# Will this change to a Trainium2 kernel pass its check?

The kernel runs 3 model parts in a row (sdxl, openelm, qwen317) on the 8 cores of one Trainium2 chip. It is written with Tile and Bass and kept as a source tree under src/, which a build step joins into one file. The check builds it, runs it in the instruction-level simulator with the race detector on, and compares the outputs with a reference. The source before the change passes.

## The change

~~~diff
--- a/src/openelm/plan.py
+++ b/src/openelm/plan.py
@@ -55,7 +55,7 @@
     *[use(f"o_h2T_all{half}", "x_e", [8, 192], "s_red1", ("o_ffn0", "q_in")[half], 1536 * half) for half in range(2)],
     use("o_part_all0", "x_a", [8, 384], "o_in", "o_red0"),
     use("o_part_all1", "x_d", [8, 384], "o_wo", "q_ffn"),
-    use("o_y_all0", "x_b", [8, 384], "q_in", "end"),
+    use("o_y_all0", "x_b", [8, 384], "q_ffn", "end"),
     use("o_y_all1", "x_e", [8, 384], "q_ffn", "end"),
 ]
 
--- a/src/schedule.py
+++ b/src/schedule.py
@@ -85,7 +85,8 @@
     resume(k, "s_red1")
     k.arena.set_banks(tr=(0, 1), mm=(2, 3, 6), bg=(4, 5), wide=(6, 3), acc=(7,), stat=(7,), warm=(7,))
     k.filler.add(ffn.background(k, 0, "bg"))
-    k.filler.take(5)
+    k.filler.take(4)
+    warm(k, 1)
     ffn.reduce(k, 1, y1)
     ffn.send_out(k, 1)
 def openelm(k):
@@ -103,19 +104,19 @@
     o_attn.attend(k)
     at(k, "o_wo")
     o_attn.project(k)
-    k.filler.drain()
+    k.filler.take(3)
     k.nc.gpsimd.memset(k.tile("s_y_all0")[:, 0, 0:1], 0.0)
-    ffn.send_parts(k, 0)
+    ffn.send_part(k, 0, 0)
     k.exchange.settle(2)
     warm(k, 2)
     resume(k, "o_ffn0")
     o_ffn.critical(k, 0, "mm")
-    k.exchange.settle(3)
+    k.filler.drain()
+    ffn.send_part(k, 0, 1)
+    k.exchange.settle(2)
     k.stream.gate(k.exchange.gates())
-    ffn.reduce(k, 0)
-    ffn.send_out(k, 0)
     k.filler.add(o_ffn.background(k, 1, "bg"))
-    k.filler.take(4)
+    k.filler.take(3)
     y1 = o_ffn.begin(k, 0, "wide")
     at(k, "o_red0")
     o_ffn.total(k, 0, y1)
@@ -123,13 +124,14 @@
     q_inputs.run(k, y1)
     k.exchange.settle()
     k.stream.gate(k.exchange.gates(early=True))
-    k.filler.drain()
-    o_ffn.send_parts(k, 1)
+    ffn.reduce(k, 0)
+    k.filler.take(3)
+    ffn.send_out(k, 0)
 def qwen(k):
     at(k, "q_ffn")
     k.arena.set_banks(tr=(0, 1), mm=(2, 3, 6, 7), bg=(4, 5), wide=(0, 1), warm=(4,))
     ffn.store(k, 0)
-    q_ffn.run(k, lambda: None, lambda: k.exchange.to_first("o_y_all0", k.tile("o_y0")[0:64]))
+    q_ffn.run(k, lambda: (k.filler.drain(), o_ffn.send_parts(k, 1)), lambda: k.exchange.to_first("o_y_all0", k.tile("o_y0")[0:64]))
     o_ffn.store(k, 0)
     y2 = q_ffn.begin(k)
     y1 = o_ffn.begin(k, 1, "bg")
--- a/src/sdxl/ffn.py
+++ b/src/sdxl/ffn.py
@@ -37,12 +37,13 @@
     firsts = [hidden(k, 1, half) for half in range(2)]
     parts = [(k.tile(f"s_part1{half}"), half, down(k, 1, half)) for half in range(2)]
     pipeline.mlp(k, banks, [k.whole(n) for n in dict.fromkeys(names)], k.tile("s_hid1"), [k.tile(f"s_act{n}") for n in range(5)], firsts, parts)
-    send_parts(k, 1)
+    for half in range(2):
+        send_part(k, 1, half)
     k.exchange.settle()
-def send_parts(k, par):
-    for half, name in enumerate((f"s_part_all{par}", f"s_part_all{par}:1")):
-        dst = k.tile(f"s_part_all{par}")[64 * half : 64 * half + 64, :, :]
-        k.exchange.scatter(name, k.tile(f"s_part{par}{half}")[:], "R (S q) j c -> S (j q) R c", dst=dst, critical=par == 1)
+def send_part(k, par, half):
+    name = (f"s_part_all{par}", f"s_part_all{par}:1")[half]
+    dst = k.tile(f"s_part_all{par}")[64 * half : 64 * half + 64, :, :]
+    k.exchange.scatter(name, k.tile(f"s_part{par}{half}")[:], "R (S q) j c -> S (j q) R c", dst=dst, critical=par == 1)
 def begin(k, par, group, more=True):
     ps, x2, row = k.bank(group, [P, cfg.QUARTER]), k.tile("s_x2"), bias_row(k, "sdxl_b_down")
     for jj in range(2):
--- a/src/sdxl/oproj.py
+++ b/src/sdxl/oproj.py
@@ -3,7 +3,7 @@
 from src.common.norms import layer_norm_pair
 from src.common.order import warm
 from src.common.rows import affine, halves, project, strides, turned
-from src.common.vectors import LISTS, column, turn
+from src.common.vectors import column
 from src.sdxl import config as cfg
 def row_banks(k):
     return [k.bank("row", [P, 320])[:] for _ in range(2)]
@@ -17,7 +17,7 @@
     for c, out in enumerate(outs):
         chain(nc, out, ((place[:, r % 2, c, :], got[:, r, :]) for r in range(8)), first=False)
     h2, h2T = k.tile("s_h2"), k.tile("s_h2T")
-    layer_norm_pair(k, halves(h2), outs, cfg.EPS, "s_ln2", lambda: warm(k, 3), lambda: [*map(lambda which: turn(k, which), LISTS), warm(k, 3)], True)
+    layer_norm_pair(k, halves(h2), outs, cfg.EPS, "s_ln2", lambda: warm(k, 3), lambda: warm(k, 6), True)
     for out, ps in zip(halves(x1), outs):
         nc.scalar.copy(out, ps)
     view, tmp = (lambda t: t[:].rearrange("p m (j i) -> p m j i", j=2)), k.tile("s_ln2_t")
--- a/src/sdxl/plan.py
+++ b/src/sdxl/plan.py
@@ -18,9 +18,9 @@
     region("vectors_rows", [128], BF16, "start", "s_oproj"),
     region("vectors3_rows", [384], BF16, "start", "s_oproj"),
     region("vectors5_rows", [640], BF16, "start", "s_oproj"),
-    region("vectors", [11], F32, "s_oproj", "q_in"),
-    region("vectors3", [15], F32, "s_oproj", "q_in"),
-    region("vectors5", [40], F32, "s_oproj", "s_ln3"),
+    region("vectors", [11], F32, "s_attn", "q_in"),
+    region("vectors3", [15], F32, "s_attn", "q_in"),
+    region("vectors5", [40], F32, "s_attn", "s_ln3"),
     region("bias_rows", [3, 1280], BF16, "start", "q_in"),
     region("group_sums", [3, 128], F32, "start", "end"),
     region("sums_tmp", [64], F32, "start", "start"),
@@ -39,7 +39,7 @@
     *[region(f"s_wcq{j}{part}", [2 + part, 1280], BF16, "start", "s_cq", ("s_attn", "s_oproj")[j * part]) for j in range(2) for part in range(2)],
     *[region(f"s_wco{j}{part}", [2 + part, 1280], BF16, "s_attn", "s_co", "s_oproj") for j in range(2) for part in range(2)],
     *[region(f"s_w{n}{j}", [5, 640], BF16, "s_oproj", "o_wo") for n in ("gate", "up") for j in range(2)],
-    *[region(f"s_wdown{n}", [3 - n, 1280], BF16, "s_cq", "o_wo", ("s_cq", "s_ffn1")[n]) for n in range(2)],
+    *[region(f"s_wdown{n}", [3 - n, 1280], BF16, "s_cq", "o_ffn0", ("s_cq", "s_ffn1")[n]) for n in range(2)],
 ]
 WORK = [
     *[region(f"s_xt{t}", [1280], BF16, "start", "s_ln1") for t in range(2)],
@@ -80,11 +80,11 @@
     *[region(f"s_h3T{n}", [10, 32 if n == "0" else 16], BF16, "s_ln3", "s_red1") for n in ("10", "11", "0")],
     *[region(f"s_act{n}", [256], BF16, "s_ffn1", "o_wo") for n in range(5)],
     region("s_hid1", [5, 256], BF16, "s_ffn1", "s_ffn1"),
-    region("s_hid0", [5, 256], BF16, "s_red1", "o_wo"),
+    region("s_hid0", [5, 256], BF16, "s_red1", "o_ffn0"),
     *[region(f"s_part1{half}", [4, 320], BF16, "s_ffn1", "o_qkv") for half in range(2)],
     *[region(f"s_part0{half}", [4, 320], BF16, "s_red1", "q_in") for half in range(2)],
     region("s_y1", [320], BF16, "s_red1", "o_red0"),
-    region("s_begun0", [320], F32, "s_ln3", "o_red0"),
+    region("s_begun0", [320], F32, "s_ln3", "q_in"),
     region("s_y0", [320], BF16, "o_ffn0", "q_ffn"),
 ]
 BUFFERS = [region(name, [n], BF16, "start", "end") for name, n in (("x_a", 3072), ("x_b", 3072), ("x_c", 2560), ("x_d", 3072), ("x_e", 3072), ("x_f", 2560))]
@@ -96,7 +96,7 @@
     *[use(f"s_h3T_all1{half}", "x_d", [8, 160], "s_oproj", "s_ffn1", 1280 * half) for half in range(2)],
     use("s_h3T_all0", "x_c", [8, 320], "s_oproj", "o_wo"),
     use("s_part_all1", "x_a", [8, 320], "s_cq", "s_red1"),
-    use("s_part_all0", "x_b", [8, 320], "s_co", "o_red0"),
+    use("s_part_all0", "x_b", [8, 320], "s_co", "q_in"),
     use("s_y_all1", "x_f", [8, 320], "s_oproj", "o_attn"),
     use("s_y_all0", "x_f", [8, 320], "o_wo", "end"),
 ]
--- a/src/sdxl/selfattn.py
+++ b/src/sdxl/selfattn.py
@@ -1,4 +1,4 @@
-from src.common import pipeline
+from src.common import pipeline, vectors
 from src.common.core import ACT, ALU, BF16, P, X
 from src.common.order import warm
 from src.sdxl.qkv import keys, values
@@ -64,6 +64,8 @@
             mix(k, 2 * n - 1, outs)
         if n - 1 in LAST:
             finish(k, LAST[n - 1], outs)
+            for which in vectors.LISTS:
+                vectors.turn(k, which)
     lines(k, 0)
     mix(k, 8, outs)
     mix(k, 9, outs)
~~~

## Review

The diff moves the second half of the sdxl parity-0 exchange, the reduce and the filler drains in src/schedule.py. This look reads that file before the change: in what order do settle, gate, filler and send calls stand?

~~~text
$ cat -n src/schedule.py | sed -n '60,139p'
60	    k.arena.now = AT["s_ckv"]
61	    ckv.project(k)
62	    issued = k.nc.gpsimd.memset(k.tile("mark")[:], 0.0)
63	    k.exchange.settle(2)
64	    x1 = oproj.begin(k)
65	    resume(k, "s_oproj", behind=issued)
66	    oproj.self_out(k, x1)
67	    k.exchange.settle()
68	    at(k, "s_cq")
69	    crossattn.queries(k)
70	    at(k, "s_cattn")
71	    crossattn.attend(k)
72	    at(k, "s_co")
73	    oproj.cross_out(k)
74	    at(k, "s_ln3")
75	    ffn.norm_and_gather(k)
76	    resume(k, "s_ffn1")
77	    k.arena.set_banks(tr=(0, 1), mm=(4, 5, 2, 3), wide=(6,), stat=(7,), warm=(7,))
78	    o_load.rope(k)
79	    o_load.mask(k)
80	    q_inputs.place(k)
81	    ffn.keep(k, 0, ffn.begin(k, 0, "mm", more=False))
82	    y1 = ffn.begin(k, 1, "wide")
83	    warm(k, 7)
84	    ffn.critical(k, "mm")
85	    resume(k, "s_red1")
86	    k.arena.set_banks(tr=(0, 1), mm=(2, 3, 6), bg=(4, 5), wide=(6, 3), acc=(7,), stat=(7,), warm=(7,))
87	    k.filler.add(ffn.background(k, 0, "bg"))
88	    k.filler.take(5)
89	    ffn.reduce(k, 1, y1)
90	    ffn.send_out(k, 1)
91	def openelm(k):
92	    k.arena.now = AT["o_in"]
93	    o_load.pad(k)
94	    k.stream.pump()
95	    ffn.store(k, 1)
96	    k.nc.gpsimd.memset(k.tile("o_V")[:, :, :, 64:65], 1.0)
97	    o_inputs.run(k)
98	    at(k, "o_qkv")
99	    o_qkv.run(k)
100	    at(k, "o_kv")
101	    o_qkv.share_kv(k)
102	    resume(k, "o_attn", early=True)
103	    o_attn.attend(k)
104	    at(k, "o_wo")
105	    o_attn.project(k)
106	    k.filler.drain()
107	    k.nc.gpsimd.memset(k.tile("s_y_all0")[:, 0, 0:1], 0.0)
108	    ffn.send_parts(k, 0)
109	    k.exchange.settle(2)
110	    warm(k, 2)
111	    resume(k, "o_ffn0")
112	    o_ffn.critical(k, 0, "mm")
113	    k.exchange.settle(3)
114	    k.stream.gate(k.exchange.gates())
115	    ffn.reduce(k, 0)
116	    ffn.send_out(k, 0)
117	    k.filler.add(o_ffn.background(k, 1, "bg"))
118	    k.filler.take(4)
119	    y1 = o_ffn.begin(k, 0, "wide")
120	    at(k, "o_red0")
121	    o_ffn.total(k, 0, y1)
122	    at(k, "q_in")
123	    q_inputs.run(k, y1)
124	    k.exchange.settle()
125	    k.stream.gate(k.exchange.gates(early=True))
126	    k.filler.drain()
127	    o_ffn.send_parts(k, 1)
128	def qwen(k):
129	    at(k, "q_ffn")
130	    k.arena.set_banks(tr=(0, 1), mm=(2, 3, 6, 7), bg=(4, 5), wide=(0, 1), warm=(4,))
131	    ffn.store(k, 0)
132	    q_ffn.run(k, lambda: None, lambda: k.exchange.to_first("o_y_all0", k.tile("o_y0")[0:64]))
133	    o_ffn.store(k, 0)
134	    y2 = q_ffn.begin(k)
135	    y1 = o_ffn.begin(k, 1, "bg")
136	    o_ffn.total(k, 1, y1)
137	    k.nc.vector.tensor_copy(k.tile("o_y1")[0:64], y1)
138	    warm(k, 12)
139	    k.exchange.to_first("o_y_all1", k.tile("o_y1")[0:64])
~~~

The lines showed the old order: both halves sent at 108, settle(2), critical, settle(3), gate, reduce and send_out; the definitions of at and resume are not in these lines. The new code sends one half at a time through k.exchange. This look follows k.exchange from that file: how do scatter, settle and gates count what is in flight, and which semaphores do they use?

~~~text
$ cat -n src/common/exchange.py | sed -n '1,80p'
1	from concourse import mybir
2	from concourse.replica_groups import get_cc_xor_peer_info
3	from src.common.core import CORES
4	GROUPS = [list(range(CORES))]
5	PIECES = {"s_op_all": 2, "s_part_all1": 2, "s_part_all0": 2, "q_part_all": 2}
6	class Exchange:
7	    def __init__(self, k):
8	        self.k, self.block, self.cc, self.sems, self.flying, self.sent, self.arrivals = k, None, None, {}, [], {}, []
9	        self.waits = []
10	    def open(self, sends):
11	        uses = self.k.arena.uses.values()
12	        names = [f"{u.name}:{n}" if n else u.name for u in uses for n in range(PIECES.get(u.name, 1))]
13	        tiles = [self.k.tile(n) for n in dict.fromkeys(u.buffer for u in uses)]
14	        self.block = self.k.tc.collective(replica_groups=GROUPS, shared_outs=[t[:] for t in tiles], sems=len(names) + sends)
15	        self.cc = self.block.__enter__()
16	        self.sems, self.local = dict(zip(names, self.cc.sems)), list(self.cc.sems[len(names) :])
17	    def settle(self, count=None):
18	        now, self.flying = (self.flying, []) if count is None else (self.flying[:count], self.flying[count:])
19	        for name, local, inc, src in now:
20	            assert self.k.arena.regions[name].last >= self.k.arena.now, f"{name} is gone, its packets may not be"
21	            self.sent[local] = self.cc.wait_inc(local, inc, acquire_for_writing=[src], block_collective=True)
22	            self.waits.append(self.sent[local].ins)
23	    def gates(self, early=False):
24	        waits, self.arrivals = self.arrivals, []
25	        sent = [self.sent.get(local, arrival) for local, arrival in waits]
26	        return sent, sent if early else [arrival for _, arrival in waits]
27	    def close(self):
28	        self.settle()
29	        assert not self.local, f"{len(self.local)} sends less than planned"
30	        self.block.__exit__(None, None, None)
31	    def _broadcast(self, name, src, dst, critical, **form):
32	        dst, local = self.k.tile(name)[:] if dst is None else dst, self.local.pop()
33	        inc = self.cc.remote_dma_broadcast_einops(dst, src, remote_sem=self.sems[name], local_sem=local, **form)
34	        self._announce(name, inc, local, self.k.nc.gpsimd.remote_dma_broadcast_local_sem_inc, src, dst, critical)
35	    def _announce(self, name, inc, local, local_inc, src, dst, critical=True):
36	        source = next(n for n, t in self.k.tiles.items() if t.tensor.name == src.tensor.name)
37	        self.flying.append((source, local, local_inc, src))
38	        arrival = self.cc.wait_inc(self.sems[name], inc, acquire=[dst])
39	        self.waits.append(arrival.ins)
40	        if critical:
41	            self.arrivals.append((local, arrival))
42	    def gather(self, name, src, pattern, dst=None, critical=True):
43	        self._broadcast(name, src, dst, critical, repeat=pattern)
44	    def scatter(self, name, src, pattern, dst=None, critical=True):
45	        self._broadcast(name, src, dst, critical, rearrange=pattern)
46	    def swap(self, name, src):
47	        dst, sem, local = self.k.tile(name)[:], self.sems[name], self.local.pop()
48	        for arm in self.k.tc.SwitchCoreId([mybir.EngineType.Pool], n=128):
49	            peer = get_cc_xor_peer_info(arm.logical, 1)
50	            engines = bin(peer.peer_dma_mask).count("1")
51	            self.cc.remote_dma(dst, src, remote_sem=sem, local_sem=local, pid=peer.peer_pid, routing_id=peer.peer_routing_id, dma_engine_mask=peer.peer_dma_mask)
52	        self._announce(name, engines, local, engines, src, dst)
53	    def to_first(self, name, src):
54	        dst, sem = self.k.tile(name)[0 : src.shape[0]], self.sems[name]
55	        for arm in self.k.tc.SwitchCoreId([mybir.EngineType.Pool], n=128):
56	            rank = arm.logical % CORES
57	            if rank:
58	                peer = get_cc_xor_peer_info(arm.logical, rank)
59	                self.cc.remote_dma(dst[:, rank, :], src, remote_sem=sem, pid=peer.peer_pid, routing_id=peer.peer_routing_id, dma_engine_mask=peer.peer_dma_mask)
60	            else:
61	                peers = [get_cc_xor_peer_info(arm.logical + r, r) for r in range(1, CORES)]
62	                self.k.nc.gpsimd.tensor_copy(dst[:, 0, :], src)
63	                self.cc.wait_inc(sem, sum(bin(p.peer_dma_mask).count("1") for p in peers), acquire=[dst])
~~~

The schedule lines showed reduce(k, 0), send_out(k, 0), keep and background being ordered around the moved calls. This look opens src/sdxl/ffn.py, which the diff also edits: what do reduce, send_out, store, background and keep read and write, and which banks do they take?

~~~text
$ cat -n src/sdxl/ffn.py | sed -n '1,80p'
1	from src.common import mlp, pipeline
2	from src.common.core import ACT, P
3	from src.common.linear import chain
4	from src.common.norms import layer_norm_pair
5	from src.common.order import warm
6	from src.common.rows import halves, strides, turned
7	from src.common.vectors import bias_row, column
8	from src.sdxl import config as cfg
9	def norm_and_gather(k):
10	    x2, h3 = k.tile("s_x2"), k.tile("s_h3")
11	    layer_norm_pair(k, halves(h3), halves(x2), cfg.EPS, "s_ln3", lambda: warm(k, 3), lambda: warm(k, 6))
12	    turn = turned(k, strides(h3, 5))[:].rearrange("p m (j h r q) -> p (m j) h r q", j=2, h=2, r=2)
13	    tmp = k.tile("s_ln3_t")
14	    view = lambda ap: ap.rearrange("p k (h q) -> p k h q", q=16)
15	    for name, halves_of in (("10", slice(0, 1)), ("11", slice(1, 2)), ("0", slice(0, 2))):
16	        own, par, n = k.tile(f"s_h3T{name}"), int(name[0]), 16 * (halves_of.stop - halves_of.start)
17	        gain, bias = (column(k, f"sdxl_{v}_m", "vectors5").unsqueeze(2).to_broadcast([P, 10, n]) for v in "gb")
18	        k.nc.vector.tensor_mul(view(tmp[:, :, 0:n]), turn[:, :, halves_of, par, :], view(gain))
19	        k.nc.vector.tensor_add(own[:], tmp[:, :, 0:n], bias)
20	        k.exchange.gather(f"s_h3T_all{name}", own[:].rearrange("p k n -> p (k n)"), "R p c -> S p R c", critical=par == 1)
21	    k.exchange.settle()
22	def hidden(k, par, half=None):
23	    hT = k.tile("s_h3T_all0" if half is None else f"s_h3T_all1{half}")
24	    lo, tokens = (0, 256) if half is None else (128 * half, 128)
25	    own = lambda t: t[..., lo : lo + tokens]
26	    rhs = lambda n: hT[:, :, 16 * n : 16 * n + 16] if half is not None else hT[:, :, n * 32 : (n + 1) * 32].rearrange("p r (h q) -> p h r q", h=2)
27	    weight = lambda i, n, cols: k.tile(f"s_w{('gate', 'up')[i]}{n % 2}")[:, n // 2, cols]
28	    acts, bias = [own(k.tile(f"s_act{n}")) for n in range(5)], tuple(column(k, f"sdxl_b_{n}") for n in ("gate", "up"))
29	    return k.tile(f"s_hid{par}")[:, :, lo : lo + tokens], tokens, cfg.KT, rhs, weight, range(0, cfg.HID, P), ACT.Gelu_apprx_tanh, acts, bias
30	def down(k, par, half):
31	    hid, part = k.tile(f"s_hid{par}"), k.tile(f"s_part{par}{half}")
32	    lhs = lambda mt: hid[:, mt, half * P : (half + 1) * P]
33	    rhs = lambda c, mt: k.tile(f"s_wdown{mt // 3}")[:, mt % 3, c * 320 : (c + 1) * 320]
34	    return [part[:, j, :] for j in range(4)], lhs, rhs, cfg.HT, cfg.QUARTER
35	def critical(k, banks):
36	    names = ["s_h3T_all10", "s_hid1", *(f"s_w{n}{j}" for n in ("gate", "up", "down") for j in range(2))]
37	    firsts = [hidden(k, 1, half) for half in range(2)]
38	    parts = [(k.tile(f"s_part1{half}"), half, down(k, 1, half)) for half in range(2)]
39	    pipeline.mlp(k, banks, [k.whole(n) for n in dict.fromkeys(names)], k.tile("s_hid1"), [k.tile(f"s_act{n}") for n in range(5)], firsts, parts)
40	    send_parts(k, 1)
41	    k.exchange.settle()
42	def send_parts(k, par):
43	    for half, name in enumerate((f"s_part_all{par}", f"s_part_all{par}:1")):
44	        dst = k.tile(f"s_part_all{par}")[64 * half : 64 * half + 64, :, :]
45	        k.exchange.scatter(name, k.tile(f"s_part{par}{half}")[:], "R (S q) j c -> S (j q) R c", dst=dst, critical=par == 1)
46	def begin(k, par, group, more=True):
47	    ps, x2, row = k.bank(group, [P, cfg.QUARTER]), k.tile("s_x2"), bias_row(k, "sdxl_b_down")
48	    for jj in range(2):
49	        k.nc.tensor.matmul(ps[:], k.spread[:, 2 * par + jj, :], x2[:, jj * 320 : (jj + 1) * 320], start=jj == 0, stop=False)
50	    for j4 in range(4):
51	        k.nc.tensor.matmul(ps[32 * j4 : 32 * j4 + 32, :], k.ones[0:1, 0:32], row[:, j4 * 320 : (j4 + 1) * 320], start=False, stop=not more)
52	    return ps
53	def keep(k, par, ps):
54	    k.nc.scalar.copy(k.tile(f"s_begun{par}")[:], ps[:])
55	def reduce(k, par, ps=None):
56	    got, y, begun = k.tile(f"s_part_all{par}"), k.tile(f"s_y{par}"), ps is not None
57	    ps = ps if begun else k.bank("wide", [P, cfg.QUARTER])
58	    chain(k.nc, ps[:], ((k.by_piece[:], got[:, r, :]) for r in range(8)), first=not begun)
59	    if begun:
60	        k.nc.vector.tensor_copy(y[:], ps[:])
61	    else:
62	        k.nc.vector.tensor_add(y[:], ps[:], k.tile(f"s_begun{par}")[:])
63	def send_out(k, par):
64	    k.exchange.to_first(f"s_y_all{par}", k.tile(f"s_y{par}")[:])
65	def store(k, par, engines="s"):
66	    every = k.tile(f"s_y_all{par}")
67	    rows = k.outs[0].rearrange("(h s q r) n -> r h q s n", h=2, s=8, r=2)
68	    for j4 in range(4):
69	        for half in range(2):
70	            at = 32 * j4 + 16 * half
71	            k.store(rows[par, half, :, :, j4 * 320 : (j4 + 1) * 320], every[at : at + 16, :, :], engines[half % len(engines)])
72	def background(k, par, banks):
73	    yield from mlp.hidden(k, banks, *hidden(k, par))
74	    for half in range(2):
75	        yield from mlp.down(k, banks, *down(k, par, half))
~~~

The exchange lines showed settle(n) popping the first n sends of flying, and ffn.py 55-62 showed reduce reading s_part_all0 and s_begun0. Hazard one: o_y_all0 shares x_b with s_part_all0, whose read is now later. Hazard two: settle counts. This look follows q_ffn.run from the schedule: when are its two lambdas called, and what is sent before the second?

~~~text
$ cat -n src/qwen317/ffn.py | sed -n '1,65p'
1	from src.common import pipeline
2	from src.common.core import ACT, P
3	from src.common.linear import chain
4	from src.qwen317 import config as cfg
5	from src.qwen317.inputs import residual
6	def weight(k, which, n, cols):
7	    j, m = (n % 4, n // 4) if n < 12 else (4, n - 12) if n < 15 else (5, 0)
8	    return k.tile(f"q_w{('gate', 'up')[which]}{j}")[:, m, cols]
9	TURNS = [[0, 4, 8], [1, 5, 9], [2, 6, 10], [3, 7, 11], [12, 13, 14, 15]]
10	def run(k, between, loaded):
11	    hT, hid = k.tile("q_hT_all"), k.tile("q_hid")
12	    rhs = lambda n: hT[:, :, 16 * n : 16 * n + 16]
13	    acts = [k.tile(f"q_act{n}") for n in range(6)]
14	    tiles = lambda name: [k.tile(f"q_w{name}{j}") for j in range(6)]
15	    first = (hid, P, cfg.KT, rhs, lambda i, n, cols: weight(k, i, n, cols), cfg.MTS, ACT.Silu, acts)
16	    pipeline.gates(k, "mm", [k.whole("q_hT_all"), *tiles("gate")], first, TURNS)
17	    between()
18	    parts, downs = [], [k.tile(f"q_wdown{n}{mt}") for n in range(2) for mt in range(6)]
19	    for n in range(2):
20	        part = k.tile(f"q_part{n}")
21	        down = lambda c, mt, n=n: downs[6 * n + mt][:, 512 * c : 512 * c + 512]
22	        parts.append((part, ([part[:, c, :] for c in range(2)], lambda mt: hid[:, mt, :], down, len(cfg.MTS), 512)))
23	    pipeline.ups(k, "mm", [k.whole("q_hT_all"), hid, *tiles("up"), *downs], first, TURNS, parts, 2)
24	    k.nc.gpsimd.tensor_copy(k.tile("q_loaded")[0:1, :], hT[0:1, 0, 0:1])
25	    k.nc.gpsimd.tensor_copy(k.tile("q_loaded")[0:1, :], downs[-1][0:1, 0:1])
26	    loaded()
27	    for n, name in enumerate(("q_part_all", "q_part_all:1")):
28	        src = k.tile(f"q_part{n}")[:].rearrange("p c n -> p (c n)").rearrange("p (j n) -> p j n", n=cfg.PIECE)
29	        k.exchange.scatter(name, src, "R (S q) j c -> S (j q) R c", dst=k.tile("q_part_all")[64 * n : 64 * n + 64, :, :])
30	def begin(k):
31	    ps = k.bank("wide", [P, cfg.PIECE])
32	    residual(k, ps)
33	    return ps
34	def finish(k, ps):
35	    nc, got, y = k.nc, k.tile("q_part_all"), k.tile("q_y")
36	    chain(nc, ps[:], ((k.ident[:], got[:, r, :]) for r in range(8)), first=False)
37	    nc.vector.tensor_copy(y[:], ps[:])
38	    k.exchange.to_first("q_y_all", y[:])
39	def store(k):
40	    every, rows = k.tile("q_y_all"), k.outs[2].rearrange("(s q) n -> q s n", s=8)
41	    for j in range(8):
42	        k.store(rows[:, :, j * cfg.PIECE : (j + 1) * cfg.PIECE], every[16 * j : 16 * j + 16, :, :], "sa"[j % 2])
~~~

The lines showed between() after gates and loaded() after the Pool copies of q_hT_all and the last down weight. Core 0 now sends its q inputs ahead of reduce, so what between() adds may have to guard x_b there. Further hazards: banks of wide, lives of regions, filler counts. From k.arena.set_banks and k.bank in the schedule: how are banks rotated and regions placed and asserted?

~~~text
$ cat -n src/common/arena.py | sed -n '1,80p'
1	from concourse import mybir
2	from src.common.stages import ORDER
3	SBUF_BYTES = 191 * 1024
4	BANKS = 8
5	BANK_BYTES = 2048
6	SIZES = {mybir.dt.float32: 4, mybir.dt.bfloat16: 2}
7	class Region:
8	    def __init__(self, name, shape, dtype, first, last, load=None):
9	        self.name, self.shape, self.dtype, self.first, self.last, self.offset = name, shape, dtype, first, last, None
10	        self.load = first if load is None else load
11	        size = SIZES[dtype]
12	        for n in shape[1:]:
13	            size *= n
14	        self.bytes = -(-size // 32) * 32
15	    def meets(self, other):
16	        return self.first <= other.last and other.first <= self.last
17	class Use:
18	    def __init__(self, name, buffer, shape, first, last, at=0):
19	        self.name, self.buffer, self.shape, self.first, self.last, self.at, self.size = name, buffer, shape, first, last, at, 1
20	        for n in shape:
21	            self.size *= n
22	    def view(self, tile):
23	        dims = "abcd"[: len(self.shape)]
24	        sizes = dict(zip(dims, self.shape))
25	        return tile[:, self.at : self.at + self.size].rearrange(f"p ({' '.join(dims)}) -> p {' '.join(dims)}", **sizes)
26	    def meets(self, other):
27	        apart = self.at >= other.at + other.size or other.at >= self.at + self.size
28	        return self.buffer == other.buffer and not apart and self.first <= other.last and other.first <= self.last
29	WEIGHTS = [(1, 1), (1, 0.5), (0.5, 0.5), (2, 1), (1, 2), (0, 1), (1, 0), (0.25, 0.5), (0.5, 1)]
30	def pack(regions, capacity=SBUF_BYTES):
31	    for n, (a, b) in enumerate(WEIGHTS):
32	        try:
33	            return place(sorted(regions, key=lambda r: -(r.bytes**a) * (r.last - r.first + 1) ** b), capacity)
34	        except MemoryError as e:
35	            if n == len(WEIGHTS) - 1:
36	                raise e
37	def place(regions, capacity):
38	    placed = []
39	    for r in regions:
40	        busy = sorted((o.offset, o.offset + o.bytes) for o in placed if o.meets(r))
41	        at = 0
42	        for lo, hi in busy:
43	            if at + r.bytes <= lo:
44	                break
45	            at = max(at, hi)
46	        if at + r.bytes > capacity:
47	            raise MemoryError(f"no room for {r.name} ({r.bytes} bytes, stages {r.first} to {r.last}) at {at}")
48	        r.offset = at
49	        placed.append(r)
50	    return {r.name: r for r in regions}
51	class Arena:
52	    def __init__(self, sbuf, psum, regions, uses):
53	        self.sbuf, self.psum, self.regions, self.now, self.serial = sbuf, psum, pack(regions), 0, 0
54	        self.banks, self.turn, self.uses = {}, {}, {u.name: u for u in uses}
55	        for u in uses:
56	            for other in uses:
57	                assert u is other or not u.meets(other), f"{u.name} and {other.name} meet in {u.buffer}"
58	    def check(self, name):
59	        r = self.uses[name] if name in self.uses else self.regions[name]
60	        assert r.first <= self.now <= r.last, f"{name} is planned for {ORDER[r.first]} to {ORDER[r.last]}, not {ORDER[self.now]}"
61	    def tile(self, name):
62	        r = self.regions[name]
63	        return self.sbuf.tile(list(r.shape), r.dtype, name=name, offset=r.offset)
64	    def set_banks(self, **groups):
65	        self.banks, self.turn = groups, dict.fromkeys(groups, 0)
66	    def bank(self, group, shape, dtype=mybir.dt.float32):
67	        choice = self.banks[group]
68	        first = choice[self.turn[group] % len(choice)]
69	        self.turn[group] += 1
70	        self.serial += 1
71	        return self.psum.tile(list(shape), dtype, name=f"{group}_{self.serial}", offset=first * BANK_BYTES)
~~~

The arena lines showed regions placed so that overlapping stage spans never share bytes, uses asserted apart, check asserting the stage, and banks rotating by a per-group turn count. In src/schedule.py the order of begin and reduce on wide is swapped. From k.bank and k.filler there: which lines of src/ take banks, set banks or take from the filler?

~~~text
$ grep -rnE '\.bank\(|set_banks\(|filler\.(take|drain|add)|"wide"|class Filler' src
src/sdxl/selfattn.py:8:    nc, banks = k.nc, [k.bank("mm", [P, 512]) for _ in range(2)]
src/sdxl/selfattn.py:22:    p, pT, ps = k.tile(f"s_P{u % 4}"), k.tile(f"s_PT{u % 4}"), k.bank("tr", [P, 4, P], BF16)
src/sdxl/selfattn.py:38:    mix, ps = k.tile("s_mix"), k.bank("tr", [P, 3, P], BF16)
src/sdxl/selfattn.py:53:    outs = [k.bank("acc", [P, 5, 65]) for _ in range(2)]
src/sdxl/ckv.py:7:        ps = k.bank("tr", [P, 4, P], BF16)
src/sdxl/ckv.py:14:    ps = k.bank("mm", [P, 2, cfg.CK])
src/sdxl/ckv.py:28:    ps, lo = k.bank("tr", [P, 5, P], BF16), 5 * half
src/sdxl/crossattn.py:18:    view = k.bank("wide_row", [P, 2, 512])[:].rearrange("p a (m q) -> p (a m) q", q=P)
src/sdxl/crossattn.py:28:    nc, pc, pcT, tr = k.nc, k.tile("s_Pc"), k.tile("s_PcT"), k.bank("tr", [P, 5, P], BF16)
src/sdxl/crossattn.py:33:    nc, pcT, V, ps = k.nc, k.tile("s_PcT"), k.tile("s_Vc"), k.bank("acc", [P, 5, 65])
src/sdxl/ffn.py:47:    ps, x2, row = k.bank(group, [P, cfg.QUARTER]), k.tile("s_x2"), bias_row(k, "sdxl_b_down")
src/sdxl/ffn.py:57:    ps = ps if begun else k.bank("wide", [P, cfg.QUARTER])
src/sdxl/qkv.py:17:        ps = k.bank("mm", [P, 256])
src/sdxl/qkv.py:25:        ps = k.bank("mm", [P, cfg.GROUP_COLS])
src/sdxl/ln1.py:18:        ps = k.bank("tr", [P, 256], BF16)
src/sdxl/oproj.py:9:    return [k.bank("row", [P, 320])[:] for _ in range(2)]
src/qwen317/inputs.py:27:    rms_split(k, h, total, cfg.EPS, cfg.WIDTH, parts, "q_rms", copy=y, meanwhile=lambda: k.filler.take(1))
src/qwen317/ffn.py:31:    ps = k.bank("wide", [P, cfg.PIECE])
src/schedule.py:50:    k.arena.set_banks(tr=(0, 1, 6, 7), warm=(5,))
src/schedule.py:56:    k.arena.set_banks(tr=(0, 1), mm=(2, 3, 4, 5), acc=(6, 7), stat=(7,), row=(2, 3, 4, 5), wide_row=(2, 4), warm=(6,))
src/schedule.py:77:    k.arena.set_banks(tr=(0, 1), mm=(4, 5, 2, 3), wide=(6,), stat=(7,), warm=(7,))
src/schedule.py:82:    y1 = ffn.begin(k, 1, "wide")
src/schedule.py:86:    k.arena.set_banks(tr=(0, 1), mm=(2, 3, 6), bg=(4, 5), wide=(6, 3), acc=(7,), stat=(7,), warm=(7,))
src/schedule.py:87:    k.filler.add(ffn.background(k, 0, "bg"))
src/schedule.py:88:    k.filler.take(5)
src/schedule.py:106:    k.filler.drain()
src/schedule.py:117:    k.filler.add(o_ffn.background(k, 1, "bg"))
src/schedule.py:118:    k.filler.take(4)
src/schedule.py:119:    y1 = o_ffn.begin(k, 0, "wide")
src/schedule.py:126:    k.filler.drain()
src/schedule.py:130:    k.arena.set_banks(tr=(0, 1), mm=(2, 3, 6, 7), bg=(4, 5), wide=(0, 1), warm=(4,))
src/common/arena.py:64:    def set_banks(self, **groups):
src/common/core.py:25:        return self.arena.bank(group, shape, dtype)
src/common/mlp.py:6:        gate, kw = k.bank(banks, [P, tokens]), {}
src/common/mlp.py:13:        up = k.bank(banks, [P, tokens])
src/common/mlp.py:22:        ps = k.bank(banks, [P, cols])
src/common/order.py:3:class Filler:
src/common/order.py:18:    ps = k.bank("warm", [P, 512]) if ps is None else ps
src/common/rows.py:21:    ps = k.bank("tr", [P, len(columns), rows], BF16)
src/common/vectors.py:23:    ps, src = k.bank("tr", [P, stride, rows + rows % 2], BF16), k.tile(f"{which}_rows")
(62 lines in all)
~~~

The list named src/common/mlp.py 6-22, src/common/order.py 3 and src/qwen317/inputs.py 27, but it stopped at 40 of 62 lines without src/openelm. From filler.take and k.exchange in the schedule hunks: which lines of src/openelm take a wide bank, take filler steps, send, or plan the o_h2T and o_part uses and o_ffn tiles?

~~~text
$ grep -rnE 'bank\(|filler|exchange\.|use\(|o_(act|hid|part|wgate|wup|w12|wdown|wffn|w2|w1|ffn|gate|up|down)[^ ]*", *\[|"q_ffn"|"wide"|yield|warm\(' src/openelm
src/openelm/inputs.py:18:    ps = k.bank("wide", [128, cfg.PIECE])
src/openelm/inputs.py:21:    rms_split(k, h[:], ps[:], cfg.EPS, cfg.WIDTH, [(k.sums[32], slice(0, cfg.PIECE))], "o_rms1", k.tile("o_row_g_a")[:], meanwhile=lambda: k.filler.take(1))
src/openelm/attn.py:10:    banks = [k.bank("mm", [P, 256]) for _ in range(3)]
src/openelm/attn.py:22:    k.filler.take(1)
src/openelm/attn.py:23:    outs = k.bank("acc", [P, 3, 65])
src/openelm/attn.py:25:        tr = k.bank("tr", [P, 2, P], BF16)
src/openelm/attn.py:34:    k.filler.take(1)
src/openelm/attn.py:37:    out = k.bank("wide", [P, cfg.PIECE])
src/openelm/attn.py:39:    ps = k.bank("tr", [P, 3, P], BF16)
src/openelm/attn.py:50:    rms_split(k, h2[:], out[:], cfg.EPS, cfg.WIDTH, [(k.sums[32], slice(0, cfg.PIECE))], "o_rms2", k.tile("o_row_g_m")[:], meanwhile=lambda: k.filler.take(1))
src/openelm/attn.py:51:    k.exchange.settle()
src/openelm/attn.py:56:        k.exchange.gather(f"o_h2T_all{half}", hT[:].rearrange("p n q -> p (n q)"), "R p c -> S p R c", critical=half == 0)
src/openelm/plan.py:13:    region("o_pick", [2, 64], F32, "start", "q_ffn"),
src/openelm/plan.py:19:    *[region(f"o_wgate{c}", [2, 3, 448], BF16, "s_red1", "q_ffn") for c in range(2)],
src/openelm/plan.py:20:    *[region(f"o_wup{c}", [2, 3, 448], BF16, "o_kv", "q_ffn", "o_attn") for c in range(2)],
src/openelm/plan.py:21:    *[region(f"o_wdown{n}", [2, 1536], BF16, "o_in", "q_ffn", ("o_attn", "o_ffn0")[n]) for n in range(2)],
src/openelm/plan.py:43:    region("o_x1", [384], F32, "o_wo", "q_ffn"),
src/openelm/plan.py:44:    *[region(f"o_act{n}", [128], BF16, "o_ffn0", "q_ffn") for n in range(4)],
src/openelm/plan.py:45:    region("o_hid0", [4, 128], BF16, "o_ffn0", "o_ffn0"),
src/openelm/plan.py:46:    region("o_hid1", [4, 128], BF16, "o_ffn0", "q_ffn"),
src/openelm/plan.py:47:    region("o_part0", [4, 384], BF16, "o_ffn0", "o_red0"),
src/openelm/plan.py:48:    region("o_part1", [4, 384], BF16, "o_ffn0", "q_out"),
src/openelm/plan.py:50:    region("o_y1", [384], BF16, "q_ffn", "end"),
src/openelm/plan.py:54:    use("o_kvT_all", "x_d", [8, 96], "s_red1", "o_attn"),
src/openelm/plan.py:55:    *[use(f"o_h2T_all{half}", "x_e", [8, 192], "s_red1", ("o_ffn0", "q_in")[half], 1536 * half) for half in range(2)],
src/openelm/plan.py:56:    use("o_part_all0", "x_a", [8, 384], "o_in", "o_red0"),
src/openelm/plan.py:57:    use("o_part_all1", "x_d", [8, 384], "o_wo", "q_ffn"),
src/openelm/plan.py:58:    use("o_y_all0", "x_b", [8, 384], "q_in", "end"),
src/openelm/plan.py:59:    use("o_y_all1", "x_e", [8, 384], "q_ffn", "end"),
src/openelm/ffn.py:20:    yield from mlp.hidden(k, banks, *first)
src/openelm/ffn.py:21:    yield from mlp.down(k, banks, *second)
src/openelm/ffn.py:24:    k.exchange.scatter(f"o_part_all{half}", part[:], "R (S q) j c -> S (j q) R c", dst=k.tile(f"o_part_all{half}")[0:64, :, :], critical=half == 0)
src/openelm/ffn.py:26:    ps = k.bank(group, [P, cfg.PIECE])[0:64]
src/openelm/load.py:29:    ps = k.bank("stat", [P, 64])
src/openelm/qkv.py:5:    ps = k.bank("wide", [P, 320])
src/openelm/qkv.py:18:    k.filler.take(1)
src/openelm/qkv.py:34:    pk = k.bank("tr", [P, P], BF16)
src/openelm/qkv.py:37:    k.exchange.gather("o_kvT_all", kvT[:, 0:96], "R p c -> S p R c")
src/openelm/qkv.py:43:    k.exchange.settle()
src/openelm/qkv.py:44:    k.filler.take(2)
(43 lines in all)
~~~

The lines showed o_h2T_all1 planned to q_in, o_part_all1 in x_d to q_ffn, and one o_part scatter per half. The x_b guard may be the arrival of o_part_all1, so it matters where wait_inc of exchange.py 38 and 63 executes. From that call: on which engine does the library put wait_inc, and does it keep program order with remote_dma?

~~~text
$ grep -rnE 'def wait_inc|block_collective|acquire_for_writing|def remote_dma|def collective|_emit_wait|def trigger_dma|engine=.*[Pp]ool.*wait' lib/concourse
(library or docs, not printed)
~~~

The search pointed to lib/concourse/tile.py 727-806, where wait_inc without block_collective appears to execute nothing on Pool; exchange.py 38 and 63 pass no such flag. That would leave the o_part_all1 arrival unable to hold Pool before loaded(). This look reads tile.py there: what do the two forms hold, and does an arrival order later sends?

~~~text
$ cat -n lib/concourse/tile.py | sed -n '727,806p'
(library or docs, not printed)
~~~

tile.py showed that a wait_inc without block_collective, on a slot that is not a kept semaphore, executes nothing itself, while later accesses of its acquire= buffers, among others, wait for the arrivals; the send of o_y0 does not read o_part_all1. Still open from the diff: the filler steps finished before send_part(k, 0, 0), how often vectors.turn runs under LAST, other tenants of x_b. Which lines decide these three?

~~~text
$ grep -rnE 'yield|"x_b"|LAST\b|LISTS|def (take|drain|turn|column)|k\.filler\.take|def critical|gather\("?f?"?q_|"q_hT|send_parts' src
src/sdxl/selfattn.py:6:LAST = {2: 0, 4: 1}
src/sdxl/selfattn.py:21:def turn(k, u):
src/sdxl/selfattn.py:65:        if n - 1 in LAST:
src/sdxl/selfattn.py:66:            finish(k, LAST[n - 1], outs)
src/sdxl/ckv.py:27:def turn(k, half):
src/sdxl/crossattn.py:27:def turn(k, s):
src/sdxl/plan.py:90:BUFFERS = [region(name, [n], BF16, "start", "end") for name, n in (("x_a", 3072), ("x_b", 3072), ("x_c", 2560), ("x_d", 3072), ("x_e", 3072), ("x_f", 2560))]
src/sdxl/plan.py:95:    use("s_ckv_all", "x_b", [8, 2, 160], "start", "s_cattn"),
src/sdxl/plan.py:99:    use("s_part_all0", "x_b", [8, 320], "s_co", "o_red0"),
src/sdxl/ffn.py:35:def critical(k, banks):
src/sdxl/ffn.py:40:    send_parts(k, 1)
src/sdxl/ffn.py:42:def send_parts(k, par):
src/sdxl/ffn.py:73:    yield from mlp.hidden(k, banks, *hidden(k, par))
src/sdxl/ffn.py:75:        yield from mlp.down(k, banks, *down(k, par, half))
src/sdxl/load.py:12:def columns(k):
src/sdxl/oproj.py:6:from src.common.vectors import LISTS, column, turn
src/sdxl/oproj.py:20:    layer_norm_pair(k, halves(h2), outs, cfg.EPS, "s_ln2", lambda: warm(k, 3), lambda: [*map(lambda which: turn(k, which), LISTS), warm(k, 3)], True)
src/qwen317/inputs.py:27:    rms_split(k, h, total, cfg.EPS, cfg.WIDTH, parts, "q_rms", copy=y, meanwhile=lambda: k.filler.take(1))
src/qwen317/inputs.py:28:    hT, ps, gain = k.tile("q_hT"), turned(k, [*strides(h, 3), h[:, 0:P]]), column(k, "qwen317_g_m", "vectors3").rearrange("p (m j) -> p m j", j=5)
src/qwen317/inputs.py:34:    k.exchange.gather("q_hT_all", hT[:].rearrange("p n q -> p (n q)"), "R p c -> S p R c")
src/qwen317/plan.py:13:    region("q_hT", [16, 16], BF16, "q_in", "q_ffn"),
src/qwen317/plan.py:22:    use("q_hT_all", "x_c", [8, 256], "o_ffn0", "q_ffn"),
src/qwen317/ffn.py:11:    hT, hid = k.tile("q_hT_all"), k.tile("q_hid")
src/qwen317/ffn.py:16:    pipeline.gates(k, "mm", [k.whole("q_hT_all"), *tiles("gate")], first, TURNS)
src/qwen317/ffn.py:23:    pipeline.ups(k, "mm", [k.whole("q_hT_all"), hid, *tiles("up"), *downs], first, TURNS, parts, 2)
src/schedule.py:88:    k.filler.take(5)
src/schedule.py:108:    ffn.send_parts(k, 0)
src/schedule.py:118:    k.filler.take(4)
src/schedule.py:127:    o_ffn.send_parts(k, 1)
src/common/mlp.py:11:        yield
src/common/mlp.py:19:        yield
src/common/mlp.py:25:        yield
src/common/order.py:8:    def take(self, units):
src/common/order.py:15:    def drain(self):
src/common/rows.py:19:def turned(k, columns):
src/common/vectors.py:3:LISTS = {
src/common/vectors.py:11:    return sum(rows for _, _, rows, _ in LISTS[which])
src/common/vectors.py:14:    for which, entries in LISTS.items():
src/common/vectors.py:21:def turn(k, which):
src/common/vectors.py:22:    stride, rows, each = STRIDES[which], rows_of(which), LISTS[which][0][2]
(57 lines in all)
~~~

The list, cut at 40 of 57 lines, showed LAST with two entries, and s_ckv_all (to s_cattn) and s_part_all0 as x_b tenants; how often turn runs stays open. The yields of src/common/mlp.py 11, 19 and 25 decide what is complete at send_part(k, 0, 0). This look asks: how many filler steps does one hidden or down use?

~~~text
$ cat -n src/common/mlp.py | sed -n '1,28p'
1	from src.common.core import ALU, P
2	from src.common.linear import chain
3	def hidden(k, banks, hid, tokens, kts, rhs, weight, mts, act, acts, bias=None):
4	    nc = k.nc
5	    for mt, at in enumerate(mts):
6	        gate, kw = k.bank(banks, [P, tokens]), {}
7	        chain(nc, gate[:], ((weight(0, n, slice(at, at + P)), rhs(n)) for n in range(kts)))
8	        if bias is not None:
9	            kw["bias"] = bias[0][:, mt : mt + 1]
10	        nc.scalar.activation(acts[mt][:], gate[:], act, **kw)
11	        yield
12	    for mt, at in enumerate(mts):
13	        up = k.bank(banks, [P, tokens])
14	        chain(nc, up[:], ((weight(1, n, slice(at, at + P)), rhs(n)) for n in range(kts)))
15	        if bias is None:
16	            nc.vector.tensor_mul(hid[:, mt, :], up[:], acts[mt][:])
17	        else:
18	            nc.vector.scalar_tensor_tensor(out=hid[:, mt, :], in0=up[:], scalar=bias[1][:, mt : mt + 1], in1=acts[mt][:], op0=ALU.add, op1=ALU.mult)
19	        yield
20	def down(k, banks, outs, lhs, rhs, mts, cols, engines="av"):
21	    for c, out in enumerate(outs):
22	        ps = k.bank(banks, [P, cols])
23	        chain(k.nc, ps[:], ((lhs(mt), rhs(c, mt)) for mt in range(mts)))
24	        k.copy(engines[c % len(engines)], out, ps[:])
25	        yield
~~~

Hidden yields twice per block and down once per output, so s_part00 needs 10 + 4 = 14 steps; the takes on loops in src/openelm were not read, so that stays open. A second stage question follows from src/openelm/ffn.py 20-24: are o_h2T_all1 (to q_in) and the other tiles named when the generator starts, or inside steps now drained at q_ffn?

~~~text
$ cat -n src/openelm/ffn.py | sed -n '1,40p'
1	from src.common import mlp, pipeline
2	from src.common.core import ACT, P
3	from src.common.linear import chain
4	from src.openelm import config as cfg
5	def parts(k, half):
6	    hT, hid, part = k.tile(f"o_h2T_all{half}"), k.tile(f"o_hid{half}"), k.tile(f"o_part{half}")
7	    rhs = lambda n: hT[:, :, 16 * n : 16 * n + 16]
8	    weight = lambda i, n, cols: k.tile(f"o_w{('gate', 'up')[i]}{n % 4 // 2}")[:, n % 2, n // 4, cols]
9	    down = lambda c, mt: k.tile(f"o_wdown{mt // 2}")[:, mt % 2, cfg.PIECE * c : cfg.PIECE * (c + 1)]
10	    acts = [k.tile(f"o_act{n}") for n in range(4)]
11	    first = (hid, P, cfg.KT, rhs, weight, cfg.MTS, ACT.Silu, acts)
12	    return first, ([part[:, j, :] for j in range(4)], lambda mt: hid[:, mt, :], down, 4, cfg.PIECE)
13	def critical(k, half, banks):
14	    first, second = parts(k, half)
15	    reads = [k.whole(n) for n in (f"o_h2T_all{half}", f"o_hid{half}", *(f"o_w{n}{j}" for n in ("gate", "up", "down") for j in range(2)))]
16	    pipeline.mlp(k, banks, reads, first[0], first[7], [first], [(k.tile(f"o_part{half}"), 0, second)])
17	    send_parts(k, half)
18	def background(k, half, banks):
19	    first, second = parts(k, half)
20	    yield from mlp.hidden(k, banks, *first)
21	    yield from mlp.down(k, banks, *second)
22	def send_parts(k, half):
23	    part = k.tile(f"o_part{half}")
24	    k.exchange.scatter(f"o_part_all{half}", part[:], "R (S q) j c -> S (j q) R c", dst=k.tile(f"o_part_all{half}")[0:64, :, :], critical=half == 0)
25	def begin(k, half, group):
26	    ps = k.bank(group, [P, cfg.PIECE])[0:64]
27	    k.nc.tensor.matmul(ps, k.tile("o_pick")[:, half, :], k.tile("o_x1")[:], start=True, stop=False)
28	    return ps
29	def total(k, half, ps):
30	    got = k.tile(f"o_part_all{half}")
31	    chain(k.nc, ps, ((k.ident[0:64, 0:64], got[0:64, r, :]) for r in range(8)), first=False)
32	def store(k, half, engines="s", behind=()):
33	    every, rows = k.tile(f"o_y_all{half}"), k.outs[1].rearrange("(h s q) n -> h q s n", h=2, s=8)
34	    for j in range(4):
35	        k.store(rows[half, :, :, j * cfg.PIECE : (j + 1) * cfg.PIECE], every[16 * j : 16 * j + 16, :, :], engines[j % len(engines)], () if j else behind)
~~~

The lines showed all o_h2T_all1, o_hid1, o_act and o_part1 tiles named at the generator's start; the earlier list of src/openelm had o_wgate, o_wup and o_wdown planned to q_ffn. The filler count before send_part(k, 0, 0) and the packing of lengthened regions stay open. What does the check report for x_b on core 0?

## Verdict

1. The change moves ffn.reduce(k, 0), which reads s_part_all0, behind q_inputs.run, and starts o_y_all0 at q_ffn. Both lie at offset 0 of x_b (sdxl/plan.py 99, openelm/plan.py 58); the stage assert in arena.py 55-57 (through meets, 26-28) compares planned stages within one program, not different cores.
2. Before, core 0 reduced (schedule.py 115) ahead of q_inputs.run (123). A peer's to_first of o_y_all0 followed the Pool copy of q_hT_all (qwen317/ffn.py 24), so core 0's later q_hT arrival likely proved that x_b had been read.
3. Now q_hT leaves core 0 before reduce. between() sends o_part_all1 after send_out, but exchange.py 38 announces the arrival without block_collective; tile.py 745-746 says that the marker of such a wait executes nothing itself, unless it is for a kept semaphore (754). o_y_all0 reads local o_y0, not o_part_all1. The s_y_all0 send goes to core 0 only (exchange.py 53-63). No line read orders a peer's write after core 0's reduce.
4. Settle counts: likely two o_h2T sends go first; then s_part00 and o_part0 settle, and s_part01 at q_in, within its life.
5. The o_h2T_all1 reads at q_ffn precede o_y_all1 through o_part_all1 data (openelm/ffn.py 29-31).
6. Open: how often the vectors are turned, the 14 filler steps before s_part00 is sent, wide banks and SBUF packing. The x_b race weighs most.

Forecast: data race.

## The check

~~~text
tile_stack_sdxl_openelm_qwen317.py: 37 modules, 1696 lines
E   concourse.bass_interp.WorkerRaceCondition: Worker process crashed during simulation: 1 (exit code 1)
E   Worker 1 raised bass_rust.RaceCondition: Multi-core race on x_b_142: prior op issued by core 0, current op issued by core 3 (detected on core 0)
E   WRITE(x_b_142) without proper synchronization with prior op READ(x_b_142) which is core 0 PE instruction #2200, but this WRITE is only synchronized with core 0 PE instructions through #2192.
E   Prior Instruction I-2754 :  PE Matmult out=[dt.float32@wide_157_2750_set:[[320, 128], [1, 320]]] in=[dt.bfloat16@x_b_142_set+960:[[3072, 128], [1, 320]], dt.bfloat16@by_piece_133_set:[[128, 128], [1, 128]]] start_tensor_calc=False stop_tensor_calc=False tile_size=(128, 128) tile_position=(0, 0) ldweights=False  layer=timed_kernel
E   Current Instruction I-3384 :  PL RemoteDMAHostgenTriggerAnt wait:S[monotonic_255]>=R[Pool_monotonic_255_cnt] out=[dt.bfloat16@x_b_142_set+1152:[[3072, 64], [1, 384]]] in=[dt.bfloat16@o_y0_2709_set:[[384, 64], [1, 384]]] local_sem_update=SyncUpdate(sync_type='semaphore', id=183, ant_name='DMAHOSTGEN3_88', update_mode='sem-add-imm', update_value=16, update_reg=None) dma_engine_masks=[65535] alu_ops=[0] n_srcs=[1] n_dsts=[1] dst_core_ids=[4] dst_routing_ids=[0] dst_write_sems=[134] dst_write_sem_names=['collective_18_88'] src_core_ids=[256] src_read_sems=[256] src_read_sem_names=['']  layer=timed_kernel
E   Prior READ AP: PhysicalAccessPattern(ap=[[3072, 128], [1, 320]], offset=960, dtype=dt.bfloat16, dynamic_ap_info=None, memref='x_b_142', memsetref='x_b_142_set', shape_register=None, bass_ap=None)
E   Current WRITE AP: PhysicalAccessPattern(ap=[[3072, 64], [1, 384]], offset=1152, dtype=dt.bfloat16, dynamic_ap_info=None, memref='x_b_142', memsetref='x_b_142_set', shape_register=None, bass_ap=None)
E   Shadow view of prior READ:567
E   Shadow view of current WRITE:2018
E   Prior Instruction Traceback:
E     File "test_sim_stack_sdxl_openelm_qwen317.py", line 1161, in test_tile_stack_sdxl_openelm_qwen317
E       _rtest()
E     File "test_sim_stack_sdxl_openelm_qwen317.py", line 867, in test_tile_stack_sdxl_openelm_qwen317
E       _ret = tile_stack_sdxl_openelm_qwen317_kernel(tc, ins, outs)
E     File "src/main.py:8, in tile_stack_sdxl_openelm_qwen317_kernel
E       schedule__run_all(tc, ins, outs)
E     File "src/schedule.py:154, in schedule__run_all
E       schedule__openelm(k)
E     File "src/schedule.py:127, in schedule__openelm
E       sdxl_ffn__reduce(k, 0)
E     File "src/sdxl/ffn.py:59, in sdxl_ffn__reduce
E       common_linear__chain(k.nc, ps[:], ((k.by_piece[:], got[:, r, :]) for r in range(8)), first=not begun)
E     File "src/common/linear.py:4, in common_linear__chain
E       made = nc.tensor.matmul(out, lhsT, rhs, start=first and n == 0, stop=n == len(pairs) - 1)
E   Current Instruction Traceback:
E     File "test_sim_stack_sdxl_openelm_qwen317.py", line 1161, in test_tile_stack_sdxl_openelm_qwen317
E       _rtest()
E     File "test_sim_stack_sdxl_openelm_qwen317.py", line 867, in test_tile_stack_sdxl_openelm_qwen317
E       _ret = tile_stack_sdxl_openelm_qwen317_kernel(tc, ins, outs)
E     File "src/main.py:8, in tile_stack_sdxl_openelm_qwen317_kernel
E       schedule__run_all(tc, ins, outs)
E     File "src/schedule.py:155, in schedule__run_all
E       schedule__qwen(k)
E     File "src/schedule.py:134, in schedule__qwen
E       qwen317_ffn__run(k, lambda: (k.filler.drain(), openelm_ffn__send_parts(k, 1)), lambda: k.exchange.to_first("o_y_all0", k.tile("o_y0")[0:64]))
E     File "src/qwen317/ffn.py:26, in qwen317_ffn__run
E       loaded()
E     File "src/schedule.py:134, in <lambda>
E       qwen317_ffn__run(k, lambda: (k.filler.drain(), openelm_ffn__send_parts(k, 1)), lambda: k.exchange.to_first("o_y_all0", k.tile("o_y0")[0:64]))
E     File "src/common/exchange.py:59, in to_first
E       self.cc.remote_dma(dst[:, rank, :], src, remote_sem=sem, pid=peer.peer_pid, routing_id=peer.peer_routing_id, dma_engine_mask=peer.peer_dma_mask)
E     File "concourse/tile.py", line 1128, in remote_dma
1 failed
~~~

## Finding the cause

The run showed core 3's to_first write on x_b at offset 1152 unordered with core 0's reduce matmul, ordered only through PE instruction 2192 against 2200. From qwen317/ffn.py 24-26, where Pool copies into q_loaded precede loaded(): which lines of src/ name q_loaded, o_part_all1 and o_y_all0 in the changed kernel, and what size is q_loaded?

~~~text
$ grep -rnE 'q_loaded|o_part_all|o_y_all0|"x_[a-f]"' src
src/sdxl/plan.py:90:BUFFERS = [region(name, [n], BF16, "start", "end") for name, n in (("x_a", 3072), ("x_b", 3072), ("x_c", 2560), ("x_d", 3072), ("x_e", 3072), ("x_f", 2560))]
src/sdxl/plan.py:93:    use("s_kv_peer", "x_f", [1418], "start", "s_attn"),
src/sdxl/plan.py:94:    use("s_op_all", "x_a", [8, 320], "start", "s_oproj"),
src/sdxl/plan.py:95:    use("s_ckv_all", "x_b", [8, 2, 160], "start", "s_cattn"),
src/sdxl/plan.py:96:    *[use(f"s_h3T_all1{half}", "x_d", [8, 160], "s_oproj", "s_ffn1", 1280 * half) for half in range(2)],
src/sdxl/plan.py:97:    use("s_h3T_all0", "x_c", [8, 320], "s_oproj", "o_wo"),
src/sdxl/plan.py:98:    use("s_part_all1", "x_a", [8, 320], "s_cq", "s_red1"),
src/sdxl/plan.py:99:    use("s_part_all0", "x_b", [8, 320], "s_co", "q_in"),
src/sdxl/plan.py:100:    use("s_y_all1", "x_f", [8, 320], "s_oproj", "o_attn"),
src/sdxl/plan.py:101:    use("s_y_all0", "x_f", [8, 320], "o_wo", "end"),
src/qwen317/plan.py:17:    region("q_loaded", [1], BF16, "q_ffn", "q_ffn"),
src/qwen317/plan.py:22:    use("q_hT_all", "x_c", [8, 256], "o_ffn0", "q_ffn"),
src/qwen317/plan.py:23:    use("q_part_all", "x_a", [8, 256], "q_in", "q_out"),
src/qwen317/plan.py:24:    use("q_y_all", "x_c", [8, 256], "q_out", "end"),
src/qwen317/ffn.py:24:    k.nc.gpsimd.tensor_copy(k.tile("q_loaded")[0:1, :], hT[0:1, 0, 0:1])
src/qwen317/ffn.py:25:    k.nc.gpsimd.tensor_copy(k.tile("q_loaded")[0:1, :], downs[-1][0:1, 0:1])
src/schedule.py:134:    q_ffn.run(k, lambda: (k.filler.drain(), o_ffn.send_parts(k, 1)), lambda: k.exchange.to_first("o_y_all0", k.tile("o_y0")[0:64]))
src/openelm/plan.py:54:    use("o_kvT_all", "x_d", [8, 96], "s_red1", "o_attn"),
src/openelm/plan.py:55:    *[use(f"o_h2T_all{half}", "x_e", [8, 192], "s_red1", ("o_ffn0", "q_in")[half], 1536 * half) for half in range(2)],
src/openelm/plan.py:56:    use("o_part_all0", "x_a", [8, 384], "o_in", "o_red0"),
src/openelm/plan.py:57:    use("o_part_all1", "x_d", [8, 384], "o_wo", "q_ffn"),
src/openelm/plan.py:58:    use("o_y_all0", "x_b", [8, 384], "q_ffn", "end"),
src/openelm/plan.py:59:    use("o_y_all1", "x_e", [8, 384], "q_ffn", "end"),
src/openelm/ffn.py:24:    k.exchange.scatter(f"o_part_all{half}", part[:], "R (S q) j c -> S (j q) R c", dst=k.tile(f"o_part_all{half}")[0:64, :, :], critical=half == 0)
src/openelm/ffn.py:30:    got = k.tile(f"o_part_all{half}")
~~~

The lines show q_loaded as one BF16 column used by two Pool copies, o_part_all1 in x_d planned to q_ffn, and no region change needed to read it there. A Pool copy of o_part_all1 ahead of to_first helps if Pool keeps both in order. From to_first's SwitchCoreId: what do the docs say about instructions across a switch and engine order?

~~~text
$ grep -rnE 'SwitchCoreId|program order|in trace order|reorder|per-engine order' docs
(library or docs, not printed)
~~~

docs/trainium-docs/engines/01-tensor-engine.md line 200 described the Pool queue as strict FIFO per processor; those lines did not show whether Tile keeps Pool operations around a switch in traced order. From SwitchCoreId in exchange.py 55: what does lib/concourse/tile.py say of scheduling across its arms?

~~~text
$ grep -rnE 'SwitchCoreId|traced order|trace order|program order|moves? across|scheduling barrier|in order on (the )?(Pool|engine)|reorder' lib/concourse/tile.py
(library or docs, not printed)
~~~

The search pointed to lib/concourse/tile.py 2623-2660 for SwitchCoreId and 607-720 for the collective's order; those list lines alone did not settle the order of Pool work. This look reads from 2623.

~~~text
$ cat -n lib/concourse/tile.py | sed -n '2623,2690p'
(library or docs, not printed)
~~~

The search also pointed to lib/concourse/tile.py 607-720 for the issue-order token of a collective, whose detail is still unread. This look reads there, following the sends of exchange.py 59: which operations does the token keep in order on the Pool queue, and what does the library ask for before a send into a released buffer?

~~~text
$ cat -n lib/concourse/tile.py | sed -n '600,679p'
(library or docs, not printed)
~~~

tile.py 600-665 showed that the token keeps the sends and markers that carry it in program order on the Pool queue, and that it says nothing of data readiness, for which acquire and acquire_for_writing are there. The copies at qwen317/ffn.py 24-25 show the local pattern. The question for this run: does a Pool read of o_part_all1 ahead of to_first order a peer's o_y_all0 write after core 0's reduce?

The message names core 3's to_first of o_y_all0 (exchange.py 59, offset 1152 of x_b) against core 0's reduce matmul on s_part_all0 (sdxl/ffn.py 59, offset 960). The change moved reduce(k, 0) behind q_inputs.run, so core 0 sends q_hT before it reads x_b; the peer's Pool copy of q_hT_all (qwen317/ffn.py 24) then likely orders the write only through PE instruction 2192, while the read is 2200. Core 0 sends o_part1 after send_out's Pool copy of s_y0, thus after reduce, but the plain wait_inc for o_part_all1 does not hold the peer's send of o_y0. Schedule.py line 127, the moved reduce, set it off.

~~~diff
--- a/src/schedule.py
+++ b/src/schedule.py
@@ -131,7 +131,8 @@
     at(k, "q_ffn")
     k.arena.set_banks(tr=(0, 1), mm=(2, 3, 6, 7), bg=(4, 5), wide=(0, 1), warm=(4,))
     ffn.store(k, 0)
-    q_ffn.run(k, lambda: (k.filler.drain(), o_ffn.send_parts(k, 1)), lambda: k.exchange.to_first("o_y_all0", k.tile("o_y0")[0:64]))
+    reduced = lambda: k.nc.gpsimd.tensor_copy(k.tile("q_loaded")[0:1, :], k.tile("o_part_all1")[0:1, 0, 0:1])
+    q_ffn.run(k, lambda: (k.filler.drain(), o_ffn.send_parts(k, 1)), lambda: (reduced(), k.exchange.to_first("o_y_all0", k.tile("o_y0")[0:64])))
     o_ffn.store(k, 0)
     y2 = q_ffn.begin(k)
     y1 = o_ffn.begin(k, 1, "bg")
~~~

The check likely passes: each core's Pool copy waits for the whole o_part_all1 arrival, core 0's part leaves behind its reduce, and to_first follows the copy on Pool. The moved reduce and the filler order stay as the change set them, and a deadlock is unlikely because each core sends before it waits.

~~~text
tile_stack_sdxl_openelm_qwen317.py: 37 modules, 1697 lines
Relative error of output 0 in the simulator: 5.028e-03
Relative error of output 1 in the simulator: 6.243e-03
Relative error of output 2 in the simulator: 7.350e-03
1 passed
~~~

## Why

The change traces ffn.reduce(k, 0) in src/schedule.py after q_inputs.run, which gathers q_hT_all. Core 0's reduce reads s_part_all0 in x_b, and the peers' to_first writes o_y_all0 into the same buffer. The first run reported a RaceCondition: core 3's write was synchronized with core 0's PE instructions only through 2192, while the read was 2200. One added Pool copy from o_part_all1, whose send is traced after the reduce, ahead of to_first made the check pass. The runs do not isolate which arrival gave the order through 2192; that of q_hT_all is likely.

In the source before the change and in the version that passed, Pool read, ahead of to_first into x_b, an arrival whose send was traced after reduce(k, 0); in the failing version, the send of the q_hT_all it read was traced before.

Read before the verdict: src/schedule.py:60-139, src/common/exchange.py:1-80, src/sdxl/ffn.py:1-80, src/qwen317/ffn.py:1-65, src/common/arena.py:1-80, lib/concourse/tile.py:727-806, src/common/mlp.py:1-28, src/openelm/ffn.py:1-40.
